# Will this change to a Trainium2 kernel pass its check?

The kernel runs 3 model parts in a row (fnetl, yuan, dsdec) on the 8 cores of one Trainium2 chip. It is written with Tile and Bass and kept as a source tree under src/, which a build step joins into one file. The check builds it, runs it in the instruction-level simulator with the race detector on, and compares the outputs with a reference. The source before the change passes.

## The change

~~~diff
--- a/src/common/constants.py
+++ b/src/common/constants.py
@@ -1,19 +1,19 @@
 import numpy as np
 from concourse import mybir
+from src.common.layout import vector
 from src.common.stream import Load
 COPY = mybir.ActivationFunctionType.Copy
 IDENT, TURN_Y, TURN_D, CAUSAL, BLOCKS = 0, 128, 256, 384, 512
 MASKED = -float(2**100)
 VECTORS = {}
 _COLUMNS = (
-    ("fnetl_g_a0", 8), ("fnetl_b_a0", 8), ("fnetl_b_m0up", 4), ("fnetl_b_m0down", 8), ("fnetl_g_b0", 8), ("fnetl_b_b0", 8),
-    ("yuan_g_a", 16), ("yuan_g_m", 16), ("dsdec_g_a", 16), ("dsdec_g_c", 4), ("dsdec_g_m", 16), ("dsdec_cos", 1), ("dsdec_sin", 1),
+    ("fnetl_g_a0", 8, 8), ("fnetl_b_a0", 8, 8), ("fnetl_b_m0up", 4, 4), ("fnetl_b_m0down", 8, 8), ("fnetl_g_b0", 8, 8), ("fnetl_b_b0", 8, 8),
+    ("yuan_g_a", 16, 8), ("yuan_g_m", 16, 8), ("dsdec_g_a", 16, 8), ("dsdec_g_m", 16, 8),
 )
 _at = 0
-for _name, _blocks in _COLUMNS:
-    VECTORS[_name] = (_at, _blocks)
+for _name, _blocks, _span in _COLUMNS:
+    VECTORS[_name] = (_at, _blocks, _span)
     _at += _blocks
-ROWS = _at
 def tables():
     t = np.zeros((128, 640), np.float32)
     t[:, :128] = np.eye(128)
@@ -26,22 +26,15 @@
         t[32 * b : 32 * b + 32, BLOCKS + b] = 1.0
     return t
 def vec(kit, name, first=0, count=None):
-    at, blocks = VECTORS[name]
-    return kit.arena["VEC"][:, at + first : at + first + (blocks if count is None else count)]
+    at, blocks, _ = VECTORS[name]
+    return kit.arena["VECB"][:, at + first : at + first + (blocks if count is None else count)]
+def vector_loads(kit, layer):
+    return [vector(kit, name, at, span) for name, (at, _, span) in VECTORS.items() if name.startswith(layer)]
 def start_tables(kit, engine):
-    a, ins, rows = kit.arena, kit.ins, kit.arena["VECR"]
+    a = kit.arena
     table = kit.nc.inline_tensor(tables(), name="tables")
     kit.stream.start(Load("IDF", a["IDF"], a["IDF"][:], table[:, 0:128]))
-    loads = [Load("TABF", a["TABF"], a["TABF"][:], table[:, 128:640])]
-    for name, (at, blocks) in VECTORS.items():
-        src = ins[name]
-        if name in ("dsdec_cos", "dsdec_sin"):
-            src = src[:, :].unsqueeze(1).to_broadcast([1, 4, 32])
-            dst = rows[at : at + 1, :].rearrange("a (r w) -> a r w", r=4)
-        else:
-            src, dst = src[:].rearrange("(r w) -> r w", w=128), rows[at : at + blocks, :]
-        loads.append(Load(name, rows, dst, src))
-    kit.stream.aside(engine, loads)
+    kit.stream.aside(engine, [Load("TABF", a["TABF"], a["TABF"][:], table[:, 128:640]), *vector_loads(kit, "fnetl")])
 def cast_tables(kit):
     nc, dve, a, hold = kit.nc, kit.dve, kit.arena, kit.stream.hold
     hold(nc.vector, "IDF")
@@ -49,12 +42,7 @@
     nc.vector.memset(a["ONES_B"][:], 1.0)
     nc.vector.memset(a["EPS"][:], 1e-6)
     return identity
-def turn_vectors(kit, bank):
-    nc, pe, dve, a = kit.nc, kit.pe, kit.dve, kit.arena
-    kit.stream.hold(nc.vector, "TABF")
-    nc.vector.tensor_copy(a["CB"][:, 128:640], a["TABF"][:])
-    kit.stream.hold(nc.tensor, "TABF")
-    turned = a.bank(bank, ROWS, dtype=mybir.dt.bfloat16)
-    pe.hold(nc.vector, pe.tick(nc.tensor.transpose(turned, a["VECR"][:ROWS, :], a["CB"][:ROWS, :ROWS])))
-    return dve.tick(nc.vector.tensor_copy(a["VEC"][:, :ROWS], turned))
+def cast_rest(kit):
+    kit.stream.hold(kit.nc.vector, "TABF")
+    kit.dve.tick(kit.nc.vector.tensor_copy(kit.arena["CB"][:, 128:640], kit.arena["TABF"][:]))
 
--- /dev/null
+++ b/src/common/layout.py
@@ -0,0 +1,16 @@
+from src.common.stream import Load
+def cols(block, span=8, size=1024):
+    first = size * (block // span)
+    return slice(first + block % span, first + size, span)
+def load(kit, place, name, pieces=1, *, span=8, key=None):
+    a, src, out = kit.arena[place], kit.ins[name], []
+    for first in range(0, src.shape[0], 128 * span):
+        whole = src[first : first + 128 * span, :].rearrange("(p k) f -> p k f", k=span)
+        at, step = first // 128, span // pieces
+        out += [Load(key or place, a, a[:, at + i : at + i + step, :], whole[:, i : i + step, :]) for i in range(0, span, step)]
+    return out
+def vector(kit, name, at, span=8):
+    src, vecb = kit.ins[name], kit.arena["VECB"]
+    blocks = src.shape[0] // 128
+    return Load(name, vecb, vecb[:, at : at + blocks].rearrange("p (h k) -> p h k", k=span), src[:].rearrange("(h p k) -> p h k", p=128, k=span))
+
--- a/src/common/plan.py
+++ b/src/common/plan.py
@@ -14,7 +14,8 @@
     "CB": ("K", 0, (128, 640), bf),
     "ONES_B": ("K", 1280, (128, 128), bf),
     "IDF": ("K", 1536, (128, 128), f32),
-    "VEC": ("K", 2048, (128, 114), f32),
+    "VECB": ("K", 2048, (128, 108), bf),
+    "TURN3": ("K", 2272, (128, 2), bf),
     "EPS": ("K", 2528, (128, 1), f32),
     "COS2": ("K", 2560, (128, 320), bf),
     "SIN2": ("K", 3200, (128, 320), bf),
@@ -29,7 +30,6 @@
     "PT": ("C", 4160, (128, 8, 2, 80), bf),
     "XO": ("C", 6720, (128, 1024), bf),
     "TABF": ("C", 8768, (128, 512), f32),
-    "VECR": ("C", 11328, (128, 128), bf),
     "CSN": ("C", 11584, (128, 2, 3, 128), bf),
     "Y0R": ("C", 13120, (128, 1024), bf),
     "WU1": ("D", 0, (128, 8, 512), bf),
@@ -46,8 +46,7 @@
     "X1B1": ("E", 27520, (128, 4, 80), bf),
     "X1R": ("E", 28160, (128, 8, 80), f32),
     "H1": ("E", 30720, (128, 4, 640), bf),
-    "FOLD": ("H", 0, (128, 4, 256), f32),
-    "BAB": ("E", 21760, (128, 8), bf),
+    "FOLD": ("H", 0, (128, 4, 256), bf),
     "Y0T": ("E", 35840, (128, 8, 80), bf),
     "WG": ("A", 0, (128, 16, 688), bf),
     "WU": ("A", 22016, (128, 16, 688), bf),
--- a/src/dsdec/loads.py
+++ b/src/dsdec/loads.py
@@ -1,6 +1,6 @@
+from src.common import constants, layout
 from src.common.stream import Load
-from src.dsdec.config import HID, KC, KD, MINE, TILES
-from src.yuan.loads import halves
+from src.dsdec.config import HID, KC, MINE, TILES
 def cache(kit):
     a, ins, out = kit.arena, kit.ins, []
     for b in range(MINE):
@@ -8,12 +8,22 @@
         out += [Load("LAT", a["LAT"], a["LAT"][:, b, t : t + 4], whole[:, t : t + 4]) for t in (0, 4)]
     rot = ins["dsdec_rot_past"][:, :, :].rearrange("b (p t) c -> p b t c", t=TILES)
     return out + [Load("ROT", a["ROT"], a["ROT"][:], rot)]
+def angles(kit):
+    t, out = kit.arena["TURN3"], []
+    for c, name in enumerate(("dsdec_cos", "dsdec_sin")):
+        out += [Load("TURN3", t, t[32 * h : 32 * h + 32, c : c + 1], kit.ins[name][:, :].rearrange("o e -> e o")) for h in range(2)]
+    return out
+def latent(kit, place, name):
+    return Load(place, kit.arena[place], kit.arena[place][:], kit.ins[name][:, :, :].rearrange("(p k) h e -> p k (h e)", k=KC))
 def plan(kit):
-    a, ins, out = kit.arena, kit.ins, cache(kit)
-    for place, name in (("WUK", "dsdec_w_uk"), ("WUV", "dsdec_w_uv")):
-        out.append(Load(place, a[place], a[place][:], ins[name][:, :, :].rearrange("(k p) h e -> p k (h e)", k=KC)))
-    out += halves(kit, "WQ3", "dsdec_w_q", KD) + halves(kit, "WKV", "dsdec_w_kv", KD, 1) + halves(kit, "WO3", "dsdec_w_o", 2)
-    out += halves(kit, "WG3", "dsdec_w_gate", KD, 4) + halves(kit, "WU3", "dsdec_w_up", KD, 4)
+    a, ins, out = kit.arena, kit.ins, constants.vector_loads(kit, "dsdec") + angles(kit) + cache(kit)
+    out += [latent(kit, "WUK", "dsdec_w_uk"), latent(kit, "WUV", "dsdec_w_uv")]
+    out += layout.load(kit, "WQ3", "dsdec_w_q") + layout.load(kit, "WKV", "dsdec_w_kv")
+    src = ins["dsdec_w_o"]
+    out += [Load("WO3", a["WO3"], a["WO3"][:, h, :], src[128 * h : 128 * h + 128, :]) for h in range(2)]
+    gate, up = layout.load(kit, "WG3", "dsdec_w_gate", 2), layout.load(kit, "WU3", "dsdec_w_up", 2)
+    for pair in zip(gate, up):
+        out += pair
     wd, src = a["WD3"], ins["dsdec_w_down"]
     out += [Load("WD3", wd, wd[:, k, :], src[128 * k : 128 * k + 128, :]) for k in range(5)]
     return out + [Load("WD3", wd, wd[: HID - 640, 5, :], src[640:HID, :])]
--- a/src/dsdec/new_token.py
+++ b/src/dsdec/new_token.py
@@ -1,4 +1,5 @@
 from concourse import mybir
+from src.common.layout import cols
 from src.dsdec.config import DOWN, KC, LATENT, MINE
 ACTF, ALU, BF = mybir.ActivationFunctionType, mybir.AluOpType, mybir.dt.bfloat16
 def run(kit, rows_bank, turned_bank, key_bank):
@@ -18,7 +19,7 @@
     dve.hold(nc.tensor, dve.tick(nc.vector.scalar_tensor_tensor(lat, rows[:, :LATENT], rate, a["GCR"][:, :], ALU.mult, ALU.mult)))
     turned = a.bank(turned_bank, 4 * KC, dtype=BF)
     for k in range(KC):
-        nc.tensor.transpose(turned[:, 4 * k : 4 * k + 3], a["LNB"][:MINE, 128 * k : 128 * k + 128], ident[:MINE, :MINE])
+        nc.tensor.transpose(turned[:, 4 * k : 4 * k + 3], a["LNB"][:MINE, cols(k, KC, LATENT)], ident[:MINE, :MINE])
     key = a.bank(key_bank, MINE, rows=64)
     ins = nc.tensor.matmul(key, a["M3S"][:DOWN, :], a["GQ"][:DOWN, 7, 30:33], start=True, stop=True)
     pe.hold(nc.vector, pe.tick(ins))
--- a/src/dsdec/stage_attend.py
+++ b/src/dsdec/stage_attend.py
@@ -1,5 +1,6 @@
 from concourse import mybir
 from src.common.constants import BLOCKS
+from src.common.layout import cols
 from src.dsdec import new_token
 from src.dsdec.config import KC, MINE, SCALE, TILES
 ACTF, ALU, AX, BF = mybir.ActivationFunctionType, mybir.AluOpType, mybir.AxisListType, mybir.dt.bfloat16
@@ -95,7 +96,7 @@
         act.hold(nc.tensor, mixed)
         turned = a.bank(7, KC * ROWS, dtype=BF)
         for k in range(KC):
-            ins = nc.tensor.transpose(turned[:, ROWS * k : ROWS * k + ROWS], a["CTX"][:ROWS, 128 * k : 128 * k + 128], a["CB"][:ROWS, :ROWS])
+            ins = nc.tensor.transpose(turned[:, ROWS * k : ROWS * k + ROWS], a["CTX"][:ROWS, cols(k, KC, 128 * KC)], a["CB"][:ROWS, :ROWS])
         pe.hold(nc.vector, pe.tick(ins))
         out = a["CS"][:].rearrange("p s (k h) -> p s k h", h=2)
         src = turned.rearrange("p (k r) -> p k r", r=32)[:, :, 0:16].rearrange("p k (s h) -> p s k h", h=2)
--- a/src/dsdec/stage_cache.py
+++ b/src/dsdec/stage_cache.py
@@ -1,5 +1,6 @@
 from concourse import mybir
-from src.common.constants import IDENT, TURN_D, vec
+from src.common.constants import IDENT, TURN_D
+from src.common.layout import cols
 from src.dsdec.config import KC, TILES
 ALU, BF = mybir.AluOpType, mybir.dt.bfloat16
 def turn_tiles(kit, banks, jobs):
@@ -22,21 +23,21 @@
     with kit.section("dsdec_prepare") as s:
         nc.vector.memset(a["QP"][:], 0.0)
         nc.vector.memset(a["QS"][:], 0.0)
-        turn = nc.vector.tensor_scalar_mul(a["M3"][:64, 64:128], a["CB"][:64, TURN_D : TURN_D + 64], vec(kit, "dsdec_sin")[:64])
+        turn = nc.vector.tensor_scalar_mul(a["M3"][:64, 64:128], a["CB"][:64, TURN_D : TURN_D + 64], a["TURN3"][:64, 1:2])
         dve.tick(turn)
         dve.chain()
-        m3, cos = a["M3"][:64, 0:64], vec(kit, "dsdec_cos")[:64]
+        m3, cos = a["M3"][:64, 0:64], a["TURN3"][:64, 0:1]
         dve.tick(nc.vector.scalar_tensor_tensor(m3, a["CB"][:64, IDENT : IDENT + 64], cos, a["M3"][:64, 64:128], ALU.mult, ALU.add))
         jobs = [(a["WUKT"][:, h, :], [a["WUK"][:, k, 128 * h : 128 * h + 128] for k in range(KC)], 128) for h in range(2)]
         turn_tiles(kit, (0, 1, 2, 3), jobs + sequence_jobs(kit, 0))
         s.ends(pe, *a.get("WUK", "LAT", "ROT", "CB"))
         s.ends(act, *a.get("WUKT", "LATT", "ROTT"))
-        s.ends(dve, *a.get("WUKT", "LATT", "ROTT", "QP", "QS", "M3", "VEC"))
+        s.ends(dve, *a.get("WUKT", "LATT", "ROTT", "QP", "QS", "M3", "TURN3"))
         s.ends_all(pe, act, dve)
 def sequence_jobs(kit, b):
     a, jobs = kit.arena, []
     for k in range(KC):
-        tiles = [a["LAT"][:, b, t, 128 * k : 128 * k + 128] for t in range(TILES)]
+        tiles = [a["LAT"][:, b, t, cols(k, KC, 128 * KC)] for t in range(TILES)]
         jobs.append((a["LATT"][:, k, b, :], tiles, 128))
     return jobs + [(a["ROTT"][:64, b, :], [a["ROT"][:, b, t, :] for t in range(TILES)], 64)]
 def turn_sequence(kit, b):
--- a/src/dsdec/stage_ffn.py
+++ b/src/dsdec/stage_ffn.py
@@ -1,4 +1,5 @@
 from concourse import mybir
+from src.common.layout import cols
 from src.dsdec import small_norm
 from src.dsdec.config import B, FT, KD, LAST
 ACTF, MULT = mybir.ActivationFunctionType, mybir.AluOpType.mult
@@ -35,12 +36,12 @@
         for m in range(KD):
             for k, (first, count) in enumerate(FT):
                 ins = nc.tensor.matmul(
-                    out[:, m, :], a["WD3"][:count, k, 128 * m : 128 * m + 128], a["HID3"][:count, k, :], start=k == 0, stop=k == len(FT) - 1
+                    out[:, m, :], a["WD3"][:count, k, cols(m)], a["HID3"][:count, k, :], start=k == 0, stop=k == len(FT) - 1
                 )
         pe.hold(nc.scalar, pe.tick(ins))
         act.tick(nc.scalar.copy(a["FS"][:], out))
         s.ends(pe, *a.get("GX", "GO", "CB", "SQ3", "ONES_B", "H3T", "WG3", "WU3", "HID3", "WD3"))
         s.ends(act, *a.get("SQ3", "LNR", "EPS", "SG3", "FS"))
-        s.ends(dve, *a.get("X4", "HT3", "H3T", "LNR", "VEC", "SG3", "HID3"))
+        s.ends(dve, *a.get("X4", "HT3", "H3T", "LNR", "VECB", "SG3", "HID3"))
         s.ends_all(pe, act, dve)
 
--- a/src/dsdec/stage_finish.py
+++ b/src/dsdec/stage_finish.py
@@ -17,7 +17,8 @@
             line, engine = (dve, nc.vector) if half else (act, nc.scalar)
             copy = nc.vector.tensor_copy if half else nc.scalar.copy
             pe.hold(engine, pe.tick(ins))
-            line.tick(copy(a["Y2R"][:B, 1024 * half : 1024 * half + 1024], rows))
+            out = a["Y2R"][:B, 1024 * half : 1024 * half + 1024].rearrange("r (p m) -> r m p", m=8)
+            line.tick(copy(out, rows.rearrange("r (m p) -> r m p", m=8)))
         s.ends(pe, *a.get("GF", "CB", "Y2T"))
         s.ends(act, a["Y2R"])
         s.ends(dve, *a.get("X4", "Y2T", "Y2R"))
--- a/src/dsdec/stage_out.py
+++ b/src/dsdec/stage_out.py
@@ -1,3 +1,4 @@
+from src.common.layout import cols
 from src.dsdec.config import B, KC, KD
 def run(kit):
     nc, a, pe, act, dve = kit.nc, kit.arena, kit.pe, kit.act, kit.dve
@@ -15,7 +16,7 @@
         for m in range(KD):
             for head in range(2):
                 ins = nc.tensor.matmul(
-                    out[:, m, :], a["WO3"][:, head, 128 * m : 128 * m + 128], a["MX3"][:, head, :], start=head == 0, stop=head == 1
+                    out[:, m, :], a["WO3"][:, head, cols(m)], a["MX3"][:, head, :], start=head == 0, stop=head == 1
                 )
         pe.hold(nc.scalar, pe.tick(ins))
         act.tick(nc.scalar.copy(a["OS"][:], out))
--- a/src/dsdec/stage_queries.py
+++ b/src/dsdec/stage_queries.py
@@ -41,6 +41,6 @@
         act.tick(nc.scalar.copy(out, by_owner(turned)))
         s.ends(pe, *a.get("SQ3", "ONES_B", "H3T", "WQ3", "WKV", "WUKT", "QB", "M3"))
         s.ends(act, *a.get("GX", "SQ3", "LNR", "EPS", "QB", "QS"))
-        s.ends(dve, *a.get("GX", "HT3", "H3T", "LNR", "VEC", "QS"))
+        s.ends(dve, *a.get("GX", "HT3", "H3T", "LNR", "VECB", "QS"))
         s.ends_all(pe, act, dve)
 
--- a/src/fnetl/dft.py
+++ b/src/fnetl/dft.py
@@ -1,4 +1,5 @@
 from concourse import mybir
+from src.common.layout import cols
 from src.fnetl.config import KD, KT, ROWS
 BANK_OF = {m: (1 + m // 3, 160 * (m % 3)) for m in range(KD)}
 V_BANKS = (4, 5)
@@ -21,7 +22,7 @@
         for m in range(KD):
             bank, at = BANK_OF[m]
             ins = nc.tensor.matmul(
-                a.bank(bank, 160, at=at), a["X"][:, i, 128 * m : 128 * m + 128], ctt[:, i, :],
+                a.bank(bank, 160, at=at), a["X"][:, i, cols(m)], ctt[:, i, :],
                 start=i == 0 and m % 3 == 0, stop=i == KT - 1, skip_group_check=True,
             )
             if i == KT - 1 and (m % 3 == 2 or m == KD - 1):
@@ -44,18 +45,19 @@
         return a.bank(V_BANKS[m // 4], ROWS, at=ROWS * (m % 4))
     for m in range(KD):
         nc.tensor.matmul(
-            value(m), a["XO"][:80, 128 * m : 128 * m + 128], ident[:80, :80], start=m % 4 == 0, stop=False, skip_group_check=True
+            value(m), a["XO"][:80, cols(m)], ident[:80, :80], start=m % 4 == 0, stop=False, skip_group_check=True
         )
     for k in range(KD):
         if k % 3 == 0:
             line, count = ready[BANK_OF[k][0]]
             line.hold(nc.tensor, count)
         for c, place in enumerate(("CD", "SD")):
-            hold(nc.tensor, f"{place}{k}")
+            if k % 2 == 0:
+                hold(nc.tensor, f"{place}{k}")
             last = k == KD - 1 and c == 1
             for m in range(KD):
                 ins = nc.tensor.matmul(
-                    value(m), a[place][:, k, 128 * m : 128 * m + 128], pt[:, k, c, :], start=False, stop=last, skip_group_check=True
+                    value(m), a[place][:, k, cols(m)], pt[:, k, c, :], start=False, stop=last, skip_group_check=True
                 )
                 if last and m % 4 == 3:
                     pe.tick(ins)
--- a/src/fnetl/loads.py
+++ b/src/fnetl/loads.py
@@ -1,15 +1,14 @@
+from src.common import constants, layout
 from src.common.stream import Load
 from src.fnetl.config import KD, KF, KT
 def plan(kit):
     a, ins = kit.arena, kit.ins
     out = [Load(f"CT{c}", a["CT"], a["CT"][:80, c, :], ins[name][:, :]) for c, name in enumerate(("fnetl_cos_t", "fnetl_sin_t"))]
     out += [Load(f"X{i}", a["X"], a["X"][:, i, :], ins["fnetl_x"][128 * i : 128 * i + 128, :]) for i in range(KT)]
-    for k in range(KD):
+    for k in range(0, KD, 2):
         for place, name in (("CD", "fnetl_cos_d"), ("SD", "fnetl_sin_d")):
-            out.append(Load(f"{place}{k}", a[place], a[place][:, k, :], ins[name][128 * k : 128 * k + 128, :]))
-    for place, name, blocks in (("WU1", "fnetl_w_m0up", KD), ("WD1", "fnetl_w_m0down", KF)):
-        whole = ins[name][:, :].rearrange("(k p) f -> p k f", k=blocks)
-        for half in (slice(0, blocks // 2), slice(blocks // 2, blocks)):
-            out.append(Load(place, a[place], a[place][:, half, :], whole[:, half, :]))
-    return out
+            rows = ins[name][:, :].rearrange("(p k) f -> p k f", k=KD)
+            out.append(Load(f"{place}{k}", a[place], a[place][:, k : k + 2, :], rows[:, k : k + 2, :]))
+    out += layout.load(kit, "WU1", "fnetl_w_m0up", 2)
+    return out + layout.load(kit, "WD1", "fnetl_w_m0down", 2, span=KF)
 
--- a/src/fnetl/stage_ffn.py
+++ b/src/fnetl/stage_ffn.py
@@ -1,11 +1,14 @@
 from concourse import mybir
 from src.common import fold, norm
 from src.common.constants import vec
+from src.common.layout import cols
 from src.fnetl.config import KD, KF, ROWS
 from src.yuan.prepare import FoldHalves
 GELU, ALU = mybir.ActivationFunctionType.Gelu_apprx_tanh, mybir.AluOpType
 HALF = 4 * ROWS
 BIAS_BANK = 7
+def hidden(m):
+    return cols(m, KF, 128 * KF)
 def residual(kit):
     nc, a, dve, pool = kit.nc, kit.arena, kit.dve, kit.pool
     both = a["STAT"][:, 0:KD]
@@ -16,14 +19,10 @@
     pool.tick(nc.gpsimd.tensor_tensor(a["X1R"][:], a["X1R"][:], norm.along(both, ROWS), ALU.add))
 def hidden_bias(kit):
     nc, a, pe, dve = kit.nc, kit.arena, kit.pe, kit.dve
-    column, out = a["BAB"], a["STAT"][:, KD : KD + KF]
-    dve.hold(nc.tensor, dve.tick(nc.vector.tensor_copy(column[:], vec(kit, "fnetl_b_a0"))))
-    sums = a.bank(BIAS_BANK, KF)
+    column, out, sums = vec(kit, "fnetl_b_a0"), a["STAT"][:, KD : KD + KF], a.bank(BIAS_BANK, KF)
     for m in range(KF):
         for k in range(KD):
-            ins = nc.tensor.matmul(
-                sums[:, m : m + 1], a["WU1"][:, k, 128 * m : 128 * m + 128], column[:, k : k + 1], start=k == 0, stop=k == KD - 1
-            )
+            ins = nc.tensor.matmul(sums[:, m : m + 1], a["WU1"][:, k, hidden(m)], column[:, k : k + 1], start=k == 0, stop=k == KD - 1)
     pe.hold(nc.vector, pe.tick(ins))
     return dve.tick(nc.vector.tensor_tensor(out, sums, vec(kit, "fnetl_b_m0up"), ALU.add)), out
 def up(kit, bias_done, bias):
@@ -36,9 +35,11 @@
             for k in range(4):
                 for h in range(2):
                     ins = nc.tensor.matmul(
-                        a.bank(2 * m + h, HALF), a["WU1"][:, 4 * part + k, 128 * m : 128 * m + 128], got[:, 4 * h : 4 * h + 4, k, :],
+                        a.bank(2 * m + h, HALF), a["WU1"][:, 4 * part + k, hidden(m)], got[:, 4 * h : 4 * h + 4, k, :],
                         start=part == 0 and k == 0, stop=part == 1 and k == 3,
                     )
+            if part == 0 and m == 0:
+                pe.tick(ins)
             if part == 1:
                 pe.hold(nc.scalar, pe.tick(ins))
                 for h in range(2):
@@ -58,7 +59,7 @@
                 act.hold(nc.tensor, filled[k])
             for h, bank in enumerate(banks):
                 ins = nc.tensor.matmul(
-                    a.bank(bank, HALF), a["WD1"][:, k, 128 * m : 128 * m + 128], a["H1"][:, k, HALF * h : HALF * h + HALF],
+                    a.bank(bank, HALF), a["WD1"][:, k, cols(m)], a["H1"][:, k, HALF * h : HALF * h + HALF],
                     start=k == 0, stop=k == KF - 1,
                 )
         full = pe.tick(ins)
@@ -84,13 +85,16 @@
         nc.scalar.preload_act_table(GELU)
         filled = up(kit, bias_done, bias)
         kit.stream.feed(until="WV", after=(pe, 2))
-        kit.stream.feed(30)
-        s.ends(pe, *a.get("IN0", "IN1", "WU1", "BAB"))
-        halves = FoldHalves(kit, "WV")
-        down(kit, s, filled, halves.step)
+        kit.stream.feed(24)
+        s.ends(pe, *a.get("IN0", "IN1", "WU1"))
+        for place in ("WK", "WQ"):
+            halves = FoldHalves(kit, place)
+            for k in range(KD):
+                halves.step(k)
+        down(kit, s, filled, FoldHalves(kit, "WV").step)
         nc.scalar.preload_act_table_set(norm.TABLES)
-        s.ends(pe, *a.get("H1", "WD1"))
-        s.ends(act, *a.get("H1", "STAT", "WV", "FOLD", "VEC"))
-        s.ends(dve, *a.get("STAT", "VEC", "BAB", "WV", "FOLD"))
+        s.ends(pe, *a.get("H1", "WD1", "VECB"))
+        s.ends(act, *a.get("H1", "STAT"))
+        s.ends(dve, *a.get("STAT", "VECB", "WK", "WQ", "WV", "FOLD"))
         s.ends_all(pe, act, dve)
 
--- a/src/fnetl/stage_norm.py
+++ b/src/fnetl/stage_norm.py
@@ -28,9 +28,9 @@
         for m in range(KD):
             ins = nc.tensor.transpose(rows[:, 128 * m : 128 * m + 128], a["Y0T"][:, m, :], a["CB"][:, :128])
         pe.hold(nc.scalar, pe.tick(ins))
-        act.tick(nc.scalar.copy(a["Y0R"][:ROWS, :], rows))
+        act.tick(nc.scalar.copy(a["Y0R"][:ROWS, :].rearrange("r (p m) -> r m p", m=KD), rows.rearrange("r (m p) -> r m p", m=KD)))
         s.ends(pe, *a.get("CB", "IDF", "X1R", "IN0", "IN1", "VB", "SQ", "SQ2", "ONES_B", "Y0T"))
         s.ends(act, *a.get("VB", "VS", "CV", "SQ", "LNR", "Y0T", "Y0R", "EPS", "SQ2"))
-        s.ends(dve, *a.get("VB", "VS", "CV", "LNR", "Y0T", "VEC"))
+        s.ends(dve, *a.get("VB", "VS", "CV", "LNR", "Y0T", "VECB"))
         s.ends_all(pe, act, dve)
 
--- a/src/fnetl/stage_rows.py
+++ b/src/fnetl/stage_rows.py
@@ -7,10 +7,11 @@
     nc, a, pe, act, dve = kit.nc, kit.arena, kit.pe, kit.act, kit.dve
     with kit.section("fnetl_rows") as s:
         constants.start_tables(kit, nc.scalar)
-        kit.stream.feed(until="WQ")
+        kit.stream.feed(until="WD1")
         nc.scalar.preload_act_table_set(norm.TABLES)
         identity = constants.cast_tables(kit)
-        full = dft.own_sums(kit, identity, lambda: constants.turn_vectors(kit, 0))
+        full = dft.own_sums(kit, identity, lambda: constants.cast_rest(kit))
+        kit.stream.hold(nc.vector, "fnetl_g_a0")
         banks = [a.bank(b, 320) for b in dft.V_BANKS]
         dve.chain()
         count, rate = norm.centered(kit, full, banks, [a.bank(6, 80), a.bank(7, 80)], vec(kit, "fnetl_g_a0"))
@@ -20,8 +21,8 @@
             out = a[f"X1B{h}"]
             dve.tick(nc.vector.tensor_tensor(out[:], a["CV"][:, 4 * h : 4 * h + 4, :], norm.over(rate, 4), MULT))
             s.ends(dve, out)
-        s.ends(pe, *a.get("CB", "CT", "CTT", "X", "XO", "CD", "SD", "PT", "VECR", "VB", "SQ", "ONES_B"))
+        s.ends(pe, *a.get("CB", "CT", "CTT", "X", "XO", "CD", "SD", "PT", "VB", "SQ", "ONES_B"))
         s.ends(act, *a.get("PT", "VB", "VS", "CV", "SQ", "LNR", "EPS"))
-        s.ends(dve, *a.get("IDF", "CB", "TABF", "VEC", "ONES_B", "EPS", "CTT", "PT", "VB", "VS", "CV", "LNR"))
+        s.ends(dve, *a.get("IDF", "CB", "TABF", "VECB", "ONES_B", "EPS", "CTT", "PT", "VB", "VS", "CV", "LNR"))
         s.ends_all(pe, act, dve)
 
--- a/src/schedule.py
+++ b/src/schedule.py
@@ -38,7 +38,6 @@
     nc.scalar.dma_start(a["XO"][:80, :], kit.ins["fnetl_x"][bass.ds(row, fnetl_config.ROWS), :])
     stage_rows.run(kit)
     gather_halves(kit, "X1B")
-    prepare.fold_keys_and_queries(kit)
     stage_ffn.run(kit)
     scatter_parts(kit)
     stage_norm.run(kit)
--- a/src/yuan/loads.py
+++ b/src/yuan/loads.py
@@ -1,9 +1,6 @@
+from src.common import constants, layout
 from src.common.stream import Load
-from src.yuan.config import HID, KD
-def halves(kit, place, name, blocks, pieces=2):
-    a, whole = kit.arena[place], kit.ins[name][:, :].rearrange("(k p) f -> p k f", k=blocks)
-    step = blocks // pieces
-    return [Load(place, a, a[:, i : i + step, :], whole[:, i : i + step, :]) for i in range(0, blocks, step)]
+from src.yuan.config import HID
 def angles(kit):
     out, csn = [], kit.arena["CSN"]
     for c, name in enumerate(("yuan_cos", "yuan_sin")):
@@ -13,12 +10,17 @@
             out.append(Load("CSN", csn, csn[:80, c, 2, half], src[240:320, :]))
     return out
 def plan(kit):
-    qk = halves(kit, "WK", "yuan_w_k", KD) + halves(kit, "WQ", "yuan_w_q", KD)
-    out = qk + angles(kit) + halves(kit, "WV", "yuan_w_v", KD) + halves(kit, "WO", "yuan_w_o", 2)
-    gate, up = (halves(kit, place, name, KD, 4) for place, name in (("WG", "yuan_w_gate"), ("WU", "yuan_w_up")))
+    out = constants.vector_loads(kit, "yuan_g_a")
+    for place, name in (("WK", "yuan_w_k"), ("WQ", "yuan_w_q"), ("WV", "yuan_w_v")):
+        out += layout.load(kit, place, name)
+    out += angles(kit)
+    wo, src = kit.arena["WO"], kit.ins["yuan_w_o"]
+    out += [Load("WO", wo, wo[:, h, :], src[128 * h : 128 * h + 128, :]) for h in range(2)]
+    gate, up = layout.load(kit, "WG", "yuan_w_gate", 2), layout.load(kit, "WU", "yuan_w_up", 2)
     for pair in zip(gate, up):
         out += pair
-    a, src = kit.arena["WDN"], kit.ins["yuan_w_down"]
-    out += [Load("WDN", a, a[:, k, :], src[128 * k : 128 * k + 128, :]) for k in range(5)]
-    return out + [Load("WDN", a, a[: HID - 640, 5, :], src[640:HID, :])]
+    out += constants.vector_loads(kit, "yuan_g_m")
+    wd, src = kit.arena["WDN"], kit.ins["yuan_w_down"]
+    out += [Load("WDN", wd, wd[:, k, :], src[128 * k : 128 * k + 128, :]) for k in range(5)]
+    return out + [Load("WDN", wd, wd[: HID - 640, 5, :], src[640:HID, :])]
 
--- a/src/yuan/prepare.py
+++ b/src/yuan/prepare.py
@@ -5,27 +5,14 @@
 RING = 4
 class FoldHalves:
     def __init__(self, kit, place):
-        self.kit, self.w, self.added = kit, kit.arena[place], []
-        kit.stream.hold(kit.nc.scalar, place)
+        self.kit, self.w = kit, kit.arena[place]
+        kit.stream.hold(kit.nc.vector, place, "yuan_g_a")
     def step(self, k):
         kit, nc, w = self.kit, self.kit.nc, self.w
         gain, high = vec(kit, "yuan_g_a"), kit.arena["FOLD"][:, k % RING, :]
-        if k >= RING:
-            kit.dve.hold(nc.scalar, self.added[k - RING])
-        scaled = kit.act.tick(nc.scalar.mul(high, w[:, k + KZ, :], gain[:, k + KZ : k + KZ + 1]))
-        kit.act.hold(nc.vector, scaled)
-        low = nc.vector.scalar_tensor_tensor(w[:, k, :], w[:, k, :], gain[:, k : k + 1], high, ALU.mult, ALU.add)
-        self.added.append(kit.dve.tick(low))
-def fold_keys_and_queries(kit):
-    nc, a, act, dve = kit.nc, kit.arena, kit.act, kit.dve
-    with kit.section("yuan_fold") as s:
-        for place in ("WK", "WQ"):
-            halves = FoldHalves(kit, place)
-            for k in range(KZ):
-                halves.step(k)
-            dve.hold(nc.scalar)
-        s.ends(act, *a.get("WK", "WQ", "FOLD", "VEC"))
-        s.ends(dve, *a.get("WK", "WQ", "FOLD", "VEC"))
+        kit.dve.tick(nc.vector.tensor_scalar_mul(high, w[:, k + KZ, :], gain[:, k + KZ : k + KZ + 1]))
+        kit.dve.chain()
+        kit.dve.tick(nc.vector.scalar_tensor_tensor(w[:, k, :], w[:, k, :], gain[:, k : k + 1], high, ALU.mult, ALU.add))
 def turn_angles(kit, bank):
     nc, a, pe, dve = kit.nc, kit.arena, kit.pe, kit.dve
     with kit.section("yuan_angles") as s:
--- a/src/yuan/stage_attention.py
+++ b/src/yuan/stage_attention.py
@@ -1,18 +1,19 @@
 from src.common import evacuate
+from src.common.layout import cols
 from src.yuan import attend, project
 from src.yuan.config import KD, ROWS
 def run(kit):
     nc, a, pe, act, dve = kit.nc, kit.arena, kit.pe, kit.act, kit.dve
     with kit.section("yuan_attention") as s:
         turned, v_done = project.run(kit)
-        kit.stream.feed(64, after=(pe, 2))
+        kit.stream.feed(40, after=(pe, 2))
         s.ends(pe, *a.get("GZ", "GZC", "WK", "WQ", "WV"))
         s.ends(kit.pool, *a.get("GZ", "GZC"))
         mixed = attend.run(kit, turned, v_done)
         act.hold(nc.tensor, mixed[-1])
         def product(m, out):
             for h in range(2):
-                ins = nc.tensor.matmul(out, a["WO"][:, h, 128 * m : 128 * m + 128], a["MIX"][:, h, :], start=h == 0, stop=h == 1)
+                ins = nc.tensor.matmul(out, a["WO"][:, h, cols(m)], a["MIX"][:, h, :], start=h == 0, stop=h == 1)
             return ins
         evacuate.by_receiver(kit, s, KD, (0, 1, 2, 3, 5, 6), product, per_part=8, tokens=ROWS)
         s.ends(pe, *a.get("AB", "QK", "V", "P", "PTT", "MIX", "WO", "CB"))
--- a/src/yuan/stage_ffn.py
+++ b/src/yuan/stage_ffn.py
@@ -1,5 +1,6 @@
 from concourse import mybir
 from src.common import evacuate, norm
+from src.common.layout import cols
 from src.yuan.config import FT, KD, ROWS, T
 SILU, MULT = mybir.ActivationFunctionType.Silu, mybir.AluOpType.mult
 BANKS = ((0, 1), (2, 3), (4, 5), (6, 7))
@@ -19,7 +20,7 @@
             return ins
         for m in range(4):
             ins = products(m, 0)
-        kit.stream.feed(12, after=(pe, pe.tick(ins)))
+        kit.stream.feed(until="WO3", after=(pe, pe.tick(ins)))
         for m, (first, count) in enumerate(FT):
             if m >= 4:
                 dve.hold(nc.tensor, made[m - 4])
@@ -32,18 +33,19 @@
             n = act.tick(nc.scalar.activation(gated, a.bank(BANKS[m % 4][0], T, rows=count), SILU))
             act.hold(nc.vector, n)
             made.append(dve.tick(nc.vector.tensor_tensor(a["HID"][:count, m, :], gated, a.bank(BANKS[m % 4][1], T, rows=count), MULT)))
-            kit.stream.feed(8, after=(pe, full))
         s.ends(pe, *a.get("IN0", "IN1", "WG", "WU"))
+        kit.stream.feed(21, after=(pe, full))
         nc.scalar.preload_act_table_set(norm.TABLES)
         def product(m, out):
             for k, (first, count) in enumerate(FT):
                 if m == 0:
                     dve.hold(nc.tensor, made[k])
                 ins = nc.tensor.matmul(
-                    out, a["WDN"][:count, k, 128 * m : 128 * m + 128], a["HID"][:count, k, :], start=k == 0, stop=k == len(FT) - 1
+                    out, a["WDN"][:count, k, cols(m)], a["HID"][:count, k, :], start=k == 0, stop=k == len(FT) - 1
                 )
             return ins
         dve.hold(nc.tensor, made[2])
+        kit.stream.hold(nc.tensor, "WDN")
         evacuate.by_receiver(kit, s, KD, (4, 5, 6, 7, 0, 1, 2, 3), product, per_part=8, tokens=ROWS)
         s.ends(pe, *a.get("HID", "WDN"))
         s.ends(act, a["SG"])
--- a/src/yuan/stage_finish.py
+++ b/src/yuan/stage_finish.py
@@ -18,7 +18,8 @@
             for j in range(KZ):
                 ins = nc.tensor.transpose(rows[:, 128 * j : 128 * j + 128], a["Y1T"][:, KZ * part + j, :], a["CB"][:, :128])
             pe.hold(nc.scalar, pe.tick(ins))
-            act.tick(nc.scalar.copy(a["Y1R"][:ROWS, 1024 * part : 1024 * part + 1024], rows))
+            out = a["Y1R"][:ROWS, 1024 * part : 1024 * part + 1024].rearrange("r (p m) -> r m p", m=KZ)
+            act.tick(nc.scalar.copy(out, rows.rearrange("r (m p) -> r m p", m=KZ)))
         s.ends(pe, *a.get("IN0", "IN1", "X2", "Y1T", "CB", "IDF"))
         s.ends(act, *a.get("Y1T", "Y1X", "Y1R"))
         s.ends(dve, *a.get("Y1T", "Y1X"))
--- a/src/yuan/stage_norm.py
+++ b/src/yuan/stage_norm.py
@@ -32,6 +32,6 @@
             s.ends(dve, out)
         s.ends(pe, *a.get("IN0", "IN1", "Y0T", "SQ2", "ONES_B", "CB"))
         s.ends(act, *a.get("SQ2", "LNR", "EPS"))
-        s.ends(dve, *a.get("X2", "HT", "LNR", "VEC"))
+        s.ends(dve, *a.get("X2", "HT", "LNR", "VECB"))
         s.ends_all(pe, act, dve)
 
~~~

## Review

The first question is which files make up src, so that the code behind the stream, the arena, the sections and the stages can be opened.

~~~text
$ wc -l src/*
    1 src/NAME
  206 src/build.py
   31 src/common/arena.py
   59 src/common/constants.py
   19 src/common/evacuate.py
   15 src/common/exchange.py
   12 src/common/fold.py
   19 src/common/kit.py
   13 src/common/lines.py
   45 src/common/norm.py
  120 src/common/plan.py
   23 src/common/section.py
   50 src/common/stream.py
   24 src/dsdec/config.py
   19 src/dsdec/loads.py
   26 src/dsdec/new_token.py
   14 src/dsdec/small_norm.py
  106 src/dsdec/stage_attend.py
   49 src/dsdec/stage_cache.py
   45 src/dsdec/stage_ffn.py
   24 src/dsdec/stage_finish.py
   25 src/dsdec/stage_out.py
   45 src/dsdec/stage_queries.py
   13 src/fnetl/config.py
   62 src/fnetl/dft.py
   14 src/fnetl/loads.py
   95 src/fnetl/stage_ffn.py
   35 src/fnetl/stage_norm.py
   26 src/fnetl/stage_rows.py
    5 src/main.py
   81 src/schedule.py
   71 src/yuan/attend.py
   19 src/yuan/config.py
   20 src/yuan/enter.py
   23 src/yuan/loads.py
   42 src/yuan/prepare.py
   59 src/yuan/project.py
   21 src/yuan/stage_attention.py
   51 src/yuan/stage_ffn.py
   25 src/yuan/stage_finish.py
   36 src/yuan/stage_norm.py
 1688 total
~~~

The listing gave 40 Python source files, with src/common/stream.py at 50 lines. The next question is how Load, feed, hold and aside order a load against earlier readers of its bytes and against later readers.

~~~text
$ cat -n src/common/stream.py | sed -n '1,50p'
1	from collections import namedtuple
2	RING = 8
3	Load = namedtuple("Load", "key target dst src")
4	Ticket = namedtuple("Ticket", "section sem value")
5	def kilobytes(load):
6	    return load.dst.free_nbytes() / 1024
7	class Stream:
8	    def __init__(self, tc):
9	        self.nc = tc.nc
10	        self.sems = [tc.alloc_semaphore(f"stream_{i}") for i in range(RING)]
11	        self.counts = [0] * RING
12	        self.turn = 0
13	        self.section = None
14	        self.pending, self.tickets = [], {}
15	        self.side, self.side_count = tc.alloc_semaphore("stream_side"), 0
16	    def enter(self, section):
17	        self.section, self.counts, self.side_count = section, [0] * RING, 0
18	    def plan(self, *lists):
19	        for loads in lists:
20	            self.pending += loads
21	    def feed(self, size=None, *, until=None, after=None):
22	        if after:
23	            after[0].hold(self.nc.sync, after[1])
24	        if until:
25	            size = sum(map(kilobytes, self.pending[: 1 + max(i for i, x in enumerate(self.pending) if x.key == until)]))
26	        while self.pending and size >= kilobytes(self.pending[0]) - 0.01:
27	            load = self.pending.pop(0)
28	            size -= kilobytes(load)
29	            self.start(load)
30	    def aside(self, engine, loads):
31	        for load in loads:
32	            engine.dma_start(load.dst, load.src).then_inc(self.side, 16)
33	        self.side_count += 16 * len(loads)
34	        for load in loads:
35	            self.section.at(self.side, self.side_count, (load.target,))
36	            self.tickets[load.key] = [Ticket(self.section, self.side, self.side_count)]
37	    def start(self, load):
38	        engine = self.nc.sync
39	        i = self.turn % RING
40	        self.turn += 1
41	        if self.counts[i]:
42	            engine.wait_ge(self.sems[i], self.counts[i])
43	        engine.dma_start(load.dst, load.src).then_inc(self.sems[i], 16)
44	        self.counts[i] += 16
45	        self.section.at(self.sems[i], self.counts[i], (load.target,))
46	        self.tickets.setdefault(load.key, []).append(Ticket(self.section, self.sems[i], self.counts[i]))
47	    def hold(self, engine, *keys):
48	        for ticket in (t for key in keys for t in self.tickets[key]):
49	            if ticket.section is self.section:
50	                engine.wait_ge(ticket.sem, ticket.value)
~~~

The listing put the placement table in src/common/plan.py at 120 lines. The question here is which tiles share bytes with VECB, TURN3, FOLD, and with each load destination.

~~~text
$ cat -n src/common/plan.py | sed -n '1,80p'
1	from concourse import mybir
2	bf, f32 = mybir.dt.bfloat16, mybir.dt.float32
3	REGIONS = {
4	    "K": 7168,
5	    "A": 44032,
6	    "B": 32768,
7	    "C": 24576,
8	    "D": 16384,
9	    "F": 27648,
10	    "H": 14336,
11	    "E": 45056,
12	}
13	PLACES = {
14	    "CB": ("K", 0, (128, 640), bf),
15	    "ONES_B": ("K", 1280, (128, 128), bf),
16	    "IDF": ("K", 1536, (128, 128), f32),
17	    "VEC": ("K", 2048, (128, 114), f32),
18	    "EPS": ("K", 2528, (128, 1), f32),
19	    "COS2": ("K", 2560, (128, 320), bf),
20	    "SIN2": ("K", 3200, (128, 320), bf),
21	    "M3": ("K", 3840, (128, 128), bf),
22	    "STAT": ("K", 4096, (128, 64), f32),
23	    "LNR": ("K", 4352, (128, 160), f32),
24	    "X": ("A", 0, (128, 5, 1024), bf),
25	    "CD": ("A", 10240, (128, 8, 1024), bf),
26	    "SD": ("A", 26624, (128, 8, 1024), bf),
27	    "CT": ("C", 0, (128, 2, 640), bf),
28	    "CTT": ("C", 2560, (128, 5, 160), bf),
29	    "PT": ("C", 4160, (128, 8, 2, 80), bf),
30	    "XO": ("C", 6720, (128, 1024), bf),
31	    "TABF": ("C", 8768, (128, 512), f32),
32	    "VECR": ("C", 11328, (128, 128), bf),
33	    "CSN": ("C", 11584, (128, 2, 3, 128), bf),
34	    "Y0R": ("C", 13120, (128, 1024), bf),
35	    "WU1": ("D", 0, (128, 8, 512), bf),
36	    "WD1": ("D", 8192, (128, 4, 1024), bf),
37	    "OUT0": ("E", 0, (128, 8, 320), bf),
38	    "OUT1": ("E", 5120, (128, 8, 320), bf),
39	    "IN0": ("E", 10240, (128, 8, 320), bf),
40	    "IN1": ("E", 15360, (128, 8, 320), bf),
41	    "VS": ("E", 20480, (128, 8, 80), f32),
42	    "VB": ("E", 37120, (128, 8, 80), bf),
43	    "CV": ("E", 23040, (128, 8, 80), f32),
44	    "SQ": ("E", 25600, (128, 8, 80), bf),
45	    "X1B0": ("E", 26880, (128, 4, 80), bf),
46	    "X1B1": ("E", 27520, (128, 4, 80), bf),
47	    "X1R": ("E", 28160, (128, 8, 80), f32),
48	    "H1": ("E", 30720, (128, 4, 640), bf),
49	    "FOLD": ("H", 0, (128, 4, 256), f32),
50	    "BAB": ("E", 21760, (128, 8), bf),
51	    "Y0T": ("E", 35840, (128, 8, 80), bf),
52	    "WG": ("A", 0, (128, 16, 688), bf),
53	    "WU": ("A", 22016, (128, 16, 688), bf),
54	    "WQ": ("B", 0, (128, 16, 256), bf),
55	    "WK": ("B", 8192, (128, 16, 256), bf),
56	    "WV": ("B", 16384, (128, 16, 256), bf),
57	    "WO": ("B", 24576, (128, 2, 2048), bf),
58	    "WDN": ("C", 0, (128, 6, 2048), bf),
59	    "GZ": ("E", 10240, (128, 8, 320), bf),
60	    "GZC": ("E", 15360, (128, 8, 320), bf),
61	    "ZN": ("E", 20480, (128, 8, 40), bf),
62	    "AB": ("E", 21120, (128, 2, 2, 320), bf),
63	    "H2T0": ("E", 21120, (128, 8, 40), bf),
64	    "H2T1": ("E", 21760, (128, 8, 40), bf),
65	    "QK": ("E", 23680, (128, 4, 320), bf),
66	    "Y1T": ("E", 23680, (128, 16, 40), bf),
67	    "V": ("E", 26240, (128, 3, 256), bf),
68	    "P": ("E", 27776, (128, 2, 3, 320), bf),
69	    "HID": ("E", 27776, (128, 6, 320), bf),
70	    "Y1R": ("E", 27776, (128, 2048), bf),
71	    "PTT": ("E", 31616, (128, 2, 3, 320), bf),
72	    "SG": ("E", 31872, (128, 2, 320), f32),
73	    "MIX": ("E", 37120, (128, 2, 320), bf),
74	    "X2": ("E", 38400, (128, 16, 40), f32),
75	    "HT": ("E", 40960, (128, 16, 40), f32),
76	    "SQ2": ("E", 43520, (128, 16, 40), bf),
77	    "WG3": ("A", 0, (128, 16, 684), bf),
78	    "WU3": ("A", 21888, (128, 16, 684), bf),
79	    "LATT": ("B", 0, (128, 4, 3, 1024), bf),
80	    "ROTT": ("B", 24576, (128, 3, 1024), bf),
~~~

The listing put the remaining placement lines after line 80 of src/common/plan.py. The question is what the rest of that table holds.

~~~text
$ cat -n src/common/plan.py | sed -n '81,120p'
81	    "WD3": ("C", 0, (128, 6, 2048), bf),
82	    "WQ3": ("D", 0, (128, 16, 384), bf),
83	    "WKV": ("D", 12288, (128, 16, 72), bf),
84	    "LAT": ("F", 0, (128, 3, 8, 512), bf),
85	    "ROT": ("F", 24576, (128, 3, 8, 64), bf),
86	    "WUK": ("H", 0, (128, 4, 256), bf),
87	    "WUV": ("H", 2048, (128, 4, 256), bf),
88	    "WUKT": ("H", 4096, (128, 2, 512), bf),
89	    "WO3": ("H", 6144, (128, 2, 2048), bf),
90	    "GCR": ("K", 4992, (3, 512), bf),
91	    "M3S": ("K", 6016, (128, 64), bf),
92	    "GO": ("E", 0, (128, 8, 384), bf),
93	    "GX": ("E", 10240, (128, 8, 384), bf),
94	    "GF": ("E", 10240, (128, 8, 384), bf),
95	    "SQ3": ("E", 20480, (128, 16, 24), bf),
96	    "H3T": ("E", 21248, (128, 16, 24), bf),
97	    "HT3": ("E", 22016, (128, 16, 24), f32),
98	    "QB": ("E", 24960, (128, 4, 24), bf),
99	    "QS": ("E", 25152, (128, 8, 36), bf),
100	    "GQ": ("E", 25728, (128, 8, 36), bf),
101	    "CS": ("E", 26304, (128, 8, 24), bf),
102	    "GC": ("E", 26688, (128, 8, 24), bf),
103	    "MX3": ("E", 27072, (128, 2, 24), bf),
104	    "LNT": ("E", 27168, (128, 5, 3), bf),
105	    "PD": ("E", 27200, (128, 3), bf),
106	    "Y2R": ("E", 27776, (128, 2048), bf),
107	    "PR": ("E", 31872, (128, 1040), bf),
108	    "FS": ("E", 31872, (128, 16, 24), bf),
109	    "PRT": ("E", 33952, (128, 9, 96), bf),
110	    "HID3": ("E", 33952, (128, 6, 24), bf),
111	    "SG3": ("E", 34240, (128, 6, 24), f32),
112	    "Y2T": ("E", 34816, (128, 16, 24), bf),
113	    "CTX": ("E", 35680, (128, 512), bf),
114	    "X4": ("E", 36704, (128, 16, 24), f32),
115	    "DR": ("E", 40960, (128, 576), f32),
116	    "OS": ("E", 40960, (128, 16, 24), bf),
117	    "LNB": ("E", 43264, (128, 512), bf),
118	    "Y1X": ("E", 44288, (128, 16, 24), bf),
119	    "QP": ("K", 6144, (128, 5, 3, 32), bf),
120	}
~~~

The listing put the section object in src/common/section.py at 23 lines. The question is what s.ends records and which accesses it lets a later load depend on.

~~~text
$ cat -n src/common/section.py | sed -n '1,23p'
1	class Section:
2	    def __init__(self, kit, name):
3	        self.kit, self.done = kit, {}
4	        self.guard = kit.tc.tile_critical(name=name, done=self.done)
5	    def __enter__(self):
6	        for line in self.kit.lines:
7	            line.n = 0
8	        self.kit.arena.touched.clear()
9	        self.kit.stream.enter(self)
10	        self.guard.__enter__()
11	        return self
12	    def ends(self, line, *tensors):
13	        self.at(line.sem, line.n, tensors)
14	    def ends_all(self, *lines):
15	        for line in lines:
16	            self.ends(line, *(self.kit.arena.banks[i] for i in sorted(self.kit.arena.touched)))
17	    def at(self, sem, value, tensors):
18	        self.done.setdefault((sem, value), []).extend(t[:] for t in tensors)
19	    def __exit__(self, *exc):
20	        for line in self.kit.lines:
21	            if line.n:
22	                self.at(line.sem, line.n, ())
23	        return self.guard.__exit__(*exc)
~~~

VECB spans K 2048 to 2264, TURN3 follows at 2272, FOLD lies on WUK at H 0, and stream waits are per section. Hazards to settle: yuan_g_a landing in VECB during readers, WUK over FOLD, dropped load waits, PE tick counts used by feed. The question here is who reads VECB and which PE tick the feed at count 2 meets.

~~~text
$ cat -n src/fnetl/stage_ffn.py | sed -n '1,80p'
1	from concourse import mybir
2	from src.common import fold, norm
3	from src.common.constants import vec
4	from src.fnetl.config import KD, KF, ROWS
5	from src.yuan.prepare import FoldHalves
6	GELU, ALU = mybir.ActivationFunctionType.Gelu_apprx_tanh, mybir.AluOpType
7	HALF = 4 * ROWS
8	BIAS_BANK = 7
9	def residual(kit):
10	    nc, a, dve, pool = kit.nc, kit.arena, kit.dve, kit.pool
11	    both = a["STAT"][:, 0:KD]
12	    dve.hold(nc.gpsimd, dve.tick(nc.vector.tensor_tensor(both, vec(kit, "fnetl_b_a0"), vec(kit, "fnetl_b_m0down"), ALU.add)))
13	    rate = norm.over(a["LNR"][:, 80 : 80 + ROWS], KD)
14	    pool.tick(nc.gpsimd.tensor_tensor(a["X1R"][:], a["CV"][:], rate, ALU.mult))
15	    pool.chain()
16	    pool.tick(nc.gpsimd.tensor_tensor(a["X1R"][:], a["X1R"][:], norm.along(both, ROWS), ALU.add))
17	def hidden_bias(kit):
18	    nc, a, pe, dve = kit.nc, kit.arena, kit.pe, kit.dve
19	    column, out = a["BAB"], a["STAT"][:, KD : KD + KF]
20	    dve.hold(nc.tensor, dve.tick(nc.vector.tensor_copy(column[:], vec(kit, "fnetl_b_a0"))))
21	    sums = a.bank(BIAS_BANK, KF)
22	    for m in range(KF):
23	        for k in range(KD):
24	            ins = nc.tensor.matmul(
25	                sums[:, m : m + 1], a["WU1"][:, k, 128 * m : 128 * m + 128], column[:, k : k + 1], start=k == 0, stop=k == KD - 1
26	            )
27	    pe.hold(nc.vector, pe.tick(ins))
28	    return dve.tick(nc.vector.tensor_tensor(out, sums, vec(kit, "fnetl_b_m0up"), ALU.add)), out
29	def up(kit, bias_done, bias):
30	    nc, a, pe, act, dve = kit.nc, kit.arena, kit.pe, kit.act, kit.dve
31	    filled = []
32	    dve.hold(nc.tensor, bias_done)
33	    for part in range(2):
34	        got = a[f"IN{part}"][:].rearrange("p r (k t) -> p r k t", k=4)
35	        for m in range(KF):
36	            for k in range(4):
37	                for h in range(2):
38	                    ins = nc.tensor.matmul(
39	                        a.bank(2 * m + h, HALF), a["WU1"][:, 4 * part + k, 128 * m : 128 * m + 128], got[:, 4 * h : 4 * h + 4, k, :],
40	                        start=part == 0 and k == 0, stop=part == 1 and k == 3,
41	                    )
42	            if part == 1:
43	                pe.hold(nc.scalar, pe.tick(ins))
44	                for h in range(2):
45	                    ins = nc.scalar.activation(a["H1"][:, m, HALF * h : HALF * h + HALF], a.bank(2 * m + h, HALF), GELU, bias=bias[:, m : m + 1])
46	                filled.append(act.tick(ins))
47	    return filled
48	def down(kit, s, filled, fold_step):
49	    nc, a, pe, act, dve = kit.nc, kit.arena, kit.pe, kit.act, kit.dve
50	    free = []
51	    for m in range(KD):
52	        banks = (2 * m % 8, 2 * m % 8 + 1)
53	        if m >= 4:
54	            act.hold(nc.tensor, free[m - 4][0])
55	            dve.hold(nc.tensor, free[m - 4][1])
56	        for k in range(KF):
57	            if m == 0:
58	                act.hold(nc.tensor, filled[k])
59	            for h, bank in enumerate(banks):
60	                ins = nc.tensor.matmul(
61	                    a.bank(bank, HALF), a["WD1"][:, k, 128 * m : 128 * m + 128], a["H1"][:, k, HALF * h : HALF * h + HALF],
62	                    start=k == 0, stop=k == KF - 1,
63	                )
64	        full = pe.tick(ins)
65	        out = fold.part_view(kit, m // 4, 4)
66	        rows = [a.bank(bank, HALF).rearrange("p (s t) -> p s t", s=4) for bank in banks]
67	        pe.hold(nc.scalar, full)
68	        one = act.tick(nc.scalar.copy(out[:, 0:4, m % 4, :], rows[0]))
69	        pe.hold(nc.vector, full)
70	        two = dve.tick(nc.vector.tensor_copy(out[:, 4:8, m % 4, :], rows[1]))
71	        free.append((one, two))
72	        if m % 4 == 3:
73	            s.ends(act, a[f"OUT{m // 4}"])
74	            s.ends(dve, a[f"OUT{m // 4}"])
75	        if m < KD - 1:
76	            fold_step(m)
77	    fold_step(KD - 1)
78	def run(kit):
79	    nc, a, pe, act, dve, pool = kit.nc, kit.arena, kit.pe, kit.act, kit.dve, kit.pool
80	    with kit.section("fnetl_ffn") as s:
~~~

The change moves the folding onto the vector engine with chain calls. The question is what tick, hold and chain do to the counts in src/common/lines.py.

~~~text
$ cat -n src/common/lines.py | sed -n '1,13p'
1	class Line:
2	    def __init__(self, tc, engine, name):
3	        self.engine = engine
4	        self.sem = tc.alloc_semaphore(f"line_{name}")
5	        self.n = 0
6	    def tick(self, instruction):
7	        instruction.then_inc(self.sem, 1)
8	        self.n += 1
9	        return self.n
10	    def hold(self, engine, count=None):
11	        engine.wait_ge(self.sem, self.n if count is None else count)
12	    def chain(self):
13	        self.engine.wait_ge(self.sem, self.n)
~~~

The change rewrites FoldHalves and removes fold_keys_and_queries. The question is what the old code of src/yuan/prepare.py orders.

~~~text
$ cat -n src/yuan/prepare.py | sed -n '1,42p'
1	from concourse import mybir
2	from src.common.constants import vec
3	from src.yuan.config import KZ
4	ALU = mybir.AluOpType
5	RING = 4
6	class FoldHalves:
7	    def __init__(self, kit, place):
8	        self.kit, self.w, self.added = kit, kit.arena[place], []
9	        kit.stream.hold(kit.nc.scalar, place)
10	    def step(self, k):
11	        kit, nc, w = self.kit, self.kit.nc, self.w
12	        gain, high = vec(kit, "yuan_g_a"), kit.arena["FOLD"][:, k % RING, :]
13	        if k >= RING:
14	            kit.dve.hold(nc.scalar, self.added[k - RING])
15	        scaled = kit.act.tick(nc.scalar.mul(high, w[:, k + KZ, :], gain[:, k + KZ : k + KZ + 1]))
16	        kit.act.hold(nc.vector, scaled)
17	        low = nc.vector.scalar_tensor_tensor(w[:, k, :], w[:, k, :], gain[:, k : k + 1], high, ALU.mult, ALU.add)
18	        self.added.append(kit.dve.tick(low))
19	def fold_keys_and_queries(kit):
20	    nc, a, act, dve = kit.nc, kit.arena, kit.act, kit.dve
21	    with kit.section("yuan_fold") as s:
22	        for place in ("WK", "WQ"):
23	            halves = FoldHalves(kit, place)
24	            for k in range(KZ):
25	                halves.step(k)
26	            dve.hold(nc.scalar)
27	        s.ends(act, *a.get("WK", "WQ", "FOLD", "VEC"))
28	        s.ends(dve, *a.get("WK", "WQ", "FOLD", "VEC"))
29	def turn_angles(kit, bank):
30	    nc, a, pe, dve = kit.nc, kit.arena, kit.pe, kit.dve
31	    with kit.section("yuan_angles") as s:
32	        turned = a.bank(bank, 640, dtype=mybir.dt.bfloat16)
33	        for c in range(2):
34	            for i, rows in enumerate((120, 120, 80)):
35	                at = 320 * c + 120 * i
36	                ins = nc.tensor.transpose(turned[:, at : at + rows], a["CSN"][:rows, c, i, :], a["CB"][:rows, :rows])
37	        pe.hold(nc.vector, pe.tick(ins))
38	        nc.vector.tensor_copy(a["COS2"][:], turned[:, 0:320])
39	        dve.tick(nc.vector.tensor_copy(a["SIN2"][:], turned[:, 320:640]))
40	        s.ends(pe, *a.get("CSN", "CB"))
41	        s.ends(dve, *a.get("COS2", "SIN2"))
42	        s.ends_all(pe, dve)
~~~

Those lines show the old order: ACT writes each FOLD slot and DVE reads it, with holds both ways. In the diff DVE does both and chains before the read, and PE count 2 now falls at the first part-0 tick. The change replaces feed sizes in the yuan feed-forward and adds a hold on WDN. The question is which weights are waited for and what the old feeds stood behind in src/yuan/stage_ffn.py.

~~~text
$ cat -n src/yuan/stage_ffn.py | sed -n '1,51p'
1	from concourse import mybir
2	from src.common import evacuate, norm
3	from src.yuan.config import FT, KD, ROWS, T
4	SILU, MULT = mybir.ActivationFunctionType.Silu, mybir.AluOpType.mult
5	BANKS = ((0, 1), (2, 3), (4, 5), (6, 7))
6	def run(kit):
7	    nc, a, pe, act, dve = kit.nc, kit.arena, kit.pe, kit.act, kit.dve
8	    with kit.section("yuan_ffn") as s:
9	        parts = [a[f"IN{part}"][:].rearrange("p r (k t) -> p r k t", k=KD // 2) for part in range(2)]
10	        made = []
11	        def products(m, part):
12	            first, count = FT[m]
13	            for k in range(KD // 2):
14	                for bank, name in zip(BANKS[m % 4], ("WG", "WU")):
15	                    ins = nc.tensor.matmul(
16	                        a.bank(bank, T, rows=count), a[name][:, KD // 2 * part + k, first : first + count], parts[part][:, :, k, :],
17	                        start=part == 0 and k == 0, stop=part == 1 and k == KD // 2 - 1,
18	                    )
19	            return ins
20	        for m in range(4):
21	            ins = products(m, 0)
22	        kit.stream.feed(12, after=(pe, pe.tick(ins)))
23	        for m, (first, count) in enumerate(FT):
24	            if m >= 4:
25	                dve.hold(nc.tensor, made[m - 4])
26	                products(m, 0)
27	            full = pe.tick(products(m, 1))
28	            pe.hold(nc.scalar, full)
29	            if m >= 2:
30	                dve.hold(nc.scalar, made[m - 2])
31	            gated = a["SG"][:count, m % 2, :]
32	            n = act.tick(nc.scalar.activation(gated, a.bank(BANKS[m % 4][0], T, rows=count), SILU))
33	            act.hold(nc.vector, n)
34	            made.append(dve.tick(nc.vector.tensor_tensor(a["HID"][:count, m, :], gated, a.bank(BANKS[m % 4][1], T, rows=count), MULT)))
35	            kit.stream.feed(8, after=(pe, full))
36	        s.ends(pe, *a.get("IN0", "IN1", "WG", "WU"))
37	        nc.scalar.preload_act_table_set(norm.TABLES)
38	        def product(m, out):
39	            for k, (first, count) in enumerate(FT):
40	                if m == 0:
41	                    dve.hold(nc.tensor, made[k])
42	                ins = nc.tensor.matmul(
43	                    out, a["WDN"][:count, k, 128 * m : 128 * m + 128], a["HID"][:count, k, :], start=k == 0, stop=k == len(FT) - 1
44	                )
45	            return ins
46	        dve.hold(nc.tensor, made[2])
47	        evacuate.by_receiver(kit, s, KD, (4, 5, 6, 7, 0, 1, 2, 3), product, per_part=8, tokens=ROWS)
48	        s.ends(pe, *a.get("HID", "WDN"))
49	        s.ends(act, a["SG"])
50	        s.ends(dve, *a.get("SG", "HID"))
51	        s.ends_all(pe, act, dve)
~~~

The section's object showed a done table handed to tile_critical. The contiguity rule for a DMA source is also open, because TURN3 is filled one 2-byte element per partition. The question is what the docs say of both: the done table and refused DMA shapes with small elements.

~~~text
$ grep -rnE 'done=|done\[|allow_slow_non_contiguous|non-contiguous.*(DMA|dma|refus|last)|must be (fp32|float32)' docs
(library or docs, not printed)
~~~

The docs grep pointed to programming-models/02-tile.md lines 135 to 160 for done, and 05-dma-engines.md line 522 to a refusal of strided last dimensions outside allow_non_contiguous_dma. The question is what follows when one tile is both read and loaded into in one section.

~~~text
$ cat -n docs/trainium-docs/programming-models/02-tile.md | sed -n '133,170p'
(library or docs, not printed)
~~~

For a section with done=, line 153 of 02-tile.md has Tile hold each body instruction until previous work on its tensors is over, and hold code that comes later and depends on how the body used a listed tile until that tile's value is reached; VECB is listed, so its uses across sections are ordered if the listed values are true. This look asks what src/dsdec/stage_attend.py reads in latent order, since the change turns CTX and the latent tiles with stride 4 and any reader left in the old order gives wrong values.

~~~text
$ cat -n src/dsdec/stage_attend.py | sed -n '8,80p'
8	    nc, a, pe = kit.nc, kit.arena, kit.pe
9	    counts = []
10	    for half in range(2):
11	        cols = slice(512 * half, 512 * half + 512)
12	        for k in range(KC + 1):
13	            for b in range(MINE):
14	                q, keys = (a["QP"][:, k, b, :], a["LATT"][:, k, b, cols]) if k < KC else (a["QP"][:64, k, b, :], a["ROTT"][:64, b, cols])
15	                out = a.bank(half, 512)[32 * b : 32 * b + 32, :]
16	                ins = nc.tensor.matmul(out, q, keys, start=k == 0, stop=k == KC)
17	        counts.append(pe.tick(ins))
18	    return counts
19	def new_score(kit):
20	    nc, a, pe = kit.nc, kit.arena, kit.pe
21	    for b in range(MINE):
22	        for k in range(KC + 1):
23	            rows = 128 if k < KC else 64
24	            out = a.bank(2, 1)[32 * b : 32 * b + 32, :]
25	            ins = nc.tensor.matmul(out, a["QP"][:rows, k, b, :], a["LNT"][:rows, k, b : b + 1], start=k == 0, stop=k == KC)
26	    return pe.tick(ins)
27	def softmax(kit, counts):
28	    nc, a, pe, act, dve = kit.nc, kit.arena, kit.pe, kit.act, kit.dve
29	    stat = a["STAT"]
30	    top, total = stat[:ROWS, 16:19], stat[:ROWS, 24:27]
31	    best, low, whole, rate = (stat[:ROWS, 32 + j : 33 + j] for j in range(4))
32	    banks = [a.bank(0, 512, rows=ROWS), a.bank(1, 512, rows=ROWS), a.bank(2, 1, rows=ROWS)]
33	    for i, bank in enumerate(banks):
34	        pe.hold(nc.vector, counts[i])
35	        dve.tick(nc.vector.tensor_reduce(top[:, i : i + 1], bank, AX.X, ALU.max))
36	    dve.chain()
37	    dve.tick(nc.vector.tensor_reduce(best, top, AX.X, ALU.max))
38	    dve.chain()
39	    dve.hold(nc.scalar, dve.tick(nc.vector.tensor_scalar_mul(low, best, -SCALE)))
40	    done = []
41	    for i, bank in enumerate(banks):
42	        cols = slice(512 * i, 512 * i + 512) if i < 2 else slice(1024, 1025)
43	        ins = nc.scalar.activation(a["PR"][:ROWS, cols], bank, ACTF.Exp, bias=low, scale=SCALE, accum_out=total[:, i : i + 1])
44	        done.append(act.tick(ins))
45	    act.hold(nc.vector, done[2])
46	    dve.tick(nc.vector.tensor_reduce(whole, total, AX.X, ALU.add))
47	    dve.chain()
48	    dve.tick(nc.vector.reciprocal(rate, whole))
49	    fresh = dve.tick(nc.vector.tensor_scalar_mul(a["PD"][:ROWS, :], a["CB"][:ROWS, BLOCKS : BLOCKS + 3], a["PR"][:ROWS, 1024:1025]))
50	    return done, fresh, rate
51	def context(kit, done, fresh):
52	    nc, a, pe, act, dve = kit.nc, kit.arena, kit.pe, kit.act, kit.dve
53	    ident, prt = a["CB"], a["PRT"]
54	    moved = []
55	    for half in range(2):
56	        act.hold(nc.tensor, done[half])
57	        turned = a.bank(3 + half, 4 * ROWS, dtype=BF)
58	        for t in range(4):
59	            at = 128 * (4 * half + t)
60	            ins = nc.tensor.transpose(turned[:, ROWS * t : ROWS * t + ROWS], a["PR"][:ROWS, at : at + 128], ident[:ROWS, :ROWS])
61	        line, engine = (act, nc.scalar) if half else (dve, nc.vector)
62	        copy = nc.scalar.copy if half else nc.vector.tensor_copy
63	        pe.hold(engine, pe.tick(ins))
64	        moved.append((line, line.tick(copy(prt[:, 4 * half : 4 * half + 4, :].rearrange("p t r -> p (t r)"), turned))))
65	    dve.hold(nc.tensor, fresh)
66	    last = a.bank(5, ROWS, rows=MINE, dtype=BF)
67	    pe.hold(nc.vector, pe.tick(nc.tensor.transpose(last, a["PD"][:ROWS, :], ident[:ROWS, :ROWS])))
68	    moved.append((dve, dve.tick(nc.vector.tensor_copy(prt[:MINE, TILES, :], last))))
69	    for t in range(TILES + 1):
70	        if t % 4 == 0:
71	            line, count = moved[t // 4]
72	            line.hold(nc.tensor, count)
73	        for b in range(MINE):
74	            out = a.bank(6, 512)[32 * b : 32 * b + 32, :]
75	            if t < TILES:
76	                p, lat = prt[:, t, 32 * b : 32 * b + 32], a["LAT"][:, b, t, :]
77	            else:
78	                p, lat = prt[:MINE, t, 32 * b : 32 * b + 32], a["LNB"][:MINE, :]
79	            ins = nc.tensor.matmul(out, p, lat, start=t == 0, stop=t == TILES)
80	    return pe.tick(ins)
~~~

The last lines showed scores and new_score using latent blocks by index k alone, so stride-4 order is the same on both sides there; context reads LAT and LNB whole, and the change turns CTX with stride 4. The rule for size-1 last dimensions and the local names of build.py stay open. Does the check pass?

## Verdict

1. Except for WO, WDN, WO3 and WD3, the change loads weights with feature 8p+k (or 4p+k) at partition p, block k, within each run of 1024 (or 512) features; loads gains directly as bf16 into VECB; folds WK, WQ and WV on DVE inside fnetl_ffn; and moves the feeds.
2. Layout: WU1 rows match cols, WD1 rows match hidden(m), and Y0R, Y1R and Y2R are written back interleaved. LATT, WUKT, LNB and CTX use stride 4 like WUK and WUV.
3. FOLD: ACT/DVE holds ordered it before. Now each step chains on DVE before it reads the slot, and a slot returns four steps later, behind further chains. WUK aliases FOLD at H 0; FOLD is listed in done, and 02-tile.md lines 153-154 order accesses at the edges of a section with done= also between aliases, that is, tensors that alloc_sbuf_tensor_at placed on shared bytes under different names.
4. VECB: bytes 2048-2264, TURN3 at 2272. The side-semaphore hold covers fnetl_g_a0; yuan_g_a has its hold; in-section loads write other columns.
5. Feeds: PE count 2 now falls in part 0, and those loads write no bytes that the section used before them. Attention's 40 KB covers the six remaining 5.375 KB gate/up pieces, yuan_g_m and one WDN piece; the other WDN pieces are guarded by the new hold. WG3/WU3 pieces overwrite WG/WU after full, the tick of the last gate/up product.
6. Deadlock: the stream waits on PE ticks made before the holds on DVE and PE.
7. Weightiest, still open: TURN3's DMA with a size-1 last dimension may be refused; as one element it likely counts as contiguous. Names joined by build.py were not read either.

Forecast: passes.

## The check

~~~text
tile_stack_fnetl_yuan_dsdec.py: 40 modules, 1539 lines
Relative error of output 0 in the simulator: 2.732e-03
Relative error of output 1 in the simulator: 6.245e-03
Relative error of output 2 in the simulator: 6.803e-03
1 passed
~~~

## What the pass rests on

The check passed, so the size-1 DMA of TURN3 and the joined names were accepted. Five of the six WDN pieces now load in the yuan_ffn section itself, where Tile adds no waits between instructions of the body. Does the check fail when the new PE hold on WDN is taken away?

The line with the hold on WDN in src/yuan/stage_ffn.py makes PE wait for the WDN loads that feed(until="WO3") issues on the sync queue in the same section. Tile orders instructions of the body against earlier work on their tensors but adds no waits between them, so the piece loaded in the attention section stays ordered, while the five later pieces have no wait before the down-projection matmuls. Those matmuls would read bytes that the DMAs write with no order between them, which should be reported as a data race even where the loads finish first in time.

~~~diff
--- a/src/yuan/stage_ffn.py
+++ b/src/yuan/stage_ffn.py
@@ -45,7 +45,6 @@
                 )
             return ins
         dve.hold(nc.tensor, made[2])
-        kit.stream.hold(nc.tensor, "WDN")
         evacuate.by_receiver(kit, s, KD, (4, 5, 6, 7, 0, 1, 2, 3), product, per_part=8, tokens=ROWS)
         s.ends(pe, *a.get("HID", "WDN"))
         s.ends(act, a["SG"])
~~~

The build should succeed and the run should fail with a data race (RaceCondition) on WDN, between a DMA write issued on the sync queue and a PE matmul read in the yuan_ffn section.

~~~text
tile_stack_fnetl_yuan_dsdec.py: 40 modules, 1538 lines
E   concourse.bass_interp.WorkerRaceCondition: Worker process crashed during simulation: 1 (exit code 1), 2 (exit code 1), 3 (exit code 1), 4 (exit code 1), 5 (exit code 1), 6 (exit code 1), 7 (exit code 1), 8 (exit code 1)
E   Worker 1 raised bass_rust.RaceCondition: Single-core race (core 0)
E   READ(timed_kernel/WDN_108) without proper synchronization with prior op WRITE(timed_kernel/WDN_108) that updates stream_7 to 96, but this READ only waited on stream_7 >= 80. The prior op is SDMA packets on HWDGE queue of SP (qSPDynamicHW) engines 0,1,2,3,4,5,6,7,8,9,10,11,12,13,14,15 (#48 on engine 0).
E   Prior Instruction I-1470 :  SP DMACopy wait:S[stream_6]>=96 out=[dt.bfloat16@timed_kernel/WDN_108_set+2048:[[12288, 128], [1, 2048]]] in=[dt.bfloat16@yuan_w_down_set+262144:[[2048, 128], [1, 2048]]] queue=qSPDynamicHW mode=Copy oob_is_err=True cce_op=AluOpType.bypass single_packet=False ant_dge_precooked=True  update:S[stream_7]+=16 layer=timed_kernel
E   Current Instruction I-1686 :  PE Matmult wait:S[line_dve]>=129 out=[dt.float32@bank4_set:[[512, 128], [1, 320]]] in=[dt.bfloat16@timed_kernel/HID_1534_set+320:[[1920, 128], [1, 320]], dt.bfloat16@timed_kernel/WDN_108_set+2048:[[12288, 128], [8, 128]]] start_tensor_calc=False stop_tensor_calc=False tile_size=(128, 128) tile_position=(0, 0)  layer=timed_kernel
E   Prior WRITE AP: PhysicalAccessPattern(ap=[[12288, 128], [1, 2048]], offset=2048, dtype=dt.bfloat16, dynamic_ap_info=None, memref='timed_kernel/WDN_108', memsetref='timed_kernel/WDN_108_set', shape_register=None, bass_ap=None)
E   Current READ AP: PhysicalAccessPattern(ap=[[12288, 128], [8, 128]], offset=2048, dtype=dt.bfloat16, dynamic_ap_info=None, memref='timed_kernel/WDN_108', memsetref='timed_kernel/WDN_108_set', shape_register=None, bass_ap=None)
E   Shadow view of prior WRITE:952
E   Shadow view of current READ:1124
E   Prior Instruction Traceback:
E     File "test_sim_stack_fnetl_yuan_dsdec.py", line 1161, in test_tile_stack_fnetl_yuan_dsdec
E       _rtest()
E     File "test_sim_stack_fnetl_yuan_dsdec.py", line 867, in test_tile_stack_fnetl_yuan_dsdec
E       _ret = tile_stack_fnetl_yuan_dsdec_kernel(tc, ins, outs)
E     File "src/main.py:5, in tile_stack_fnetl_yuan_dsdec_kernel
E       schedule__run(tc, ins, outs)
E     File "src/schedule.py:24, in schedule__run
E       schedule__yuan(kit)
E     File "src/schedule.py:53, in schedule__yuan
E       yuan_stage_ffn__run(kit)
E     File "src/yuan/stage_ffn.py:23, in yuan_stage_ffn__run
E       kit.stream.feed(until="WO3", after=(pe, pe.tick(ins)))
E     File "src/common/stream.py:29, in feed
E       self.start(load)
E     File "src/common/stream.py:43, in start
E       engine.dma_start(load.dst, load.src).then_inc(self.sems[i], 16)
E   Current Instruction Traceback:
E     File "test_sim_stack_fnetl_yuan_dsdec.py", line 1161, in test_tile_stack_fnetl_yuan_dsdec
E       _rtest()
E     File "test_sim_stack_fnetl_yuan_dsdec.py", line 867, in test_tile_stack_fnetl_yuan_dsdec
E       _ret = tile_stack_fnetl_yuan_dsdec_kernel(tc, ins, outs)
E     File "src/main.py:5, in tile_stack_fnetl_yuan_dsdec_kernel
E       schedule__run(tc, ins, outs)
E     File "src/schedule.py:24, in schedule__run
E       schedule__yuan(kit)
E     File "src/schedule.py:53, in schedule__yuan
E       yuan_stage_ffn__run(kit)
E     File "src/yuan/stage_ffn.py:48, in yuan_stage_ffn__run
E       common_evacuate__by_receiver(kit, s, yuan_config__KD, (4, 5, 6, 7, 0, 1, 2, 3), product, per_part=8, tokens=yuan_config__ROWS)
E     File "src/common/evacuate.py:11, in common_evacuate__by_receiver
...
E     File "src/yuan/stage_ffn.py:43, in product
E       ins = nc.tensor.matmul(
E   caused by RuntimeError: in instruction I-1686: OpDebugInfo(OpDebugInfoData { op_name: None, tensorizer_id: None, filename: Some("tile_stack_fnetl_yuan_dsdec.py"), lineno: Some(1405), bass_funcname: Some("yuan_stage_ffn__run.<locals>.product"), kernel_name: Some("test_tile_stack_fnetl_yuan_dsdec:timed_kernel"), 
E   (The other workers' errors are in this exception's `raised`, and on stderr.)
1 failed
~~~

## Why

The change leaves five of the six WDN loads to the yuan_ffn section, where feed(until="WO3") issues them on the sync queue. In src/yuan/stage_ffn.py, the new stream.hold(nc.tensor, "WDN") makes PE wait for their stream semaphores before the down-projection matmuls. With that line removed, the detector raised RaceCondition: a matmul read WDN block 1 having waited only for stream_7 >= 80, while the load of that block brings it to 96. With the line present, the check passed. The runs do not isolate the DVE chain in FoldHalves, the hold on fnetl_g_a0 or the stride orders. In these runs, WDN block 1, loaded in the section that reads it, raced without a PE wait on its load and passed with one; for a load of an earlier section, stream.hold adds no wait.

Read before the verdict: src/common/stream.py:1-50, src/common/plan.py:1-80, src/common/plan.py:81-120, src/common/section.py:1-23, src/fnetl/stage_ffn.py:1-80, src/common/lines.py:1-13, src/yuan/prepare.py:1-42, src/yuan/stage_ffn.py:1-51, docs/trainium-docs/programming-models/02-tile.md:133-170, src/dsdec/stage_attend.py:8-80.
